# Will this change to a Trainium2 kernel pass its check?

The kernel runs 3 model parts in a row (wan, longf, mobilellm) on the 8 cores of one Trainium2 chip. It is written with Tile and Bass and kept as a source tree under src/, which a build step joins into one file. The check builds it, runs it in the instruction-level simulator with the race detector on, and compares the outputs with a reference. The source before the change passes.

## The change

~~~diff
--- a/src/common/rows.py
+++ b/src/common/rows.py
@@ -2,7 +2,9 @@
 OWN = 80
 def turn_rows(kit, s, dsts, src, banks, ready):
     pe = s.pe
-    for j, dst in enumerate(dsts):
+    for j in range(len(ready)):
+        dst, at = (dsts[j], 0) if len(dsts) > 1 else (dsts[0], 3 * j)
+        out = dst[:, at:at + 3, :]
         p = kit.bank16(banks[j])[:, 0:3 * OWN]
         pe.after(s.dve, ready[j])
         for f in range(3):
@@ -10,7 +12,7 @@
         line = s.act if j % 2 else s.dve
         line.after(pe, pe.did(last))
         view = p.rearrange("p (a b) -> p a b", a=3)
-        line.did(line.engine.activation(dst[:], view, ACT.Copy) if line is s.act else line.engine.tensor_copy(dst[:], view))
+        line.did(line.engine.activation(out, view, ACT.Copy) if line is s.act else line.engine.tensor_copy(out, view))
         s.finish(line, dst, kit.ps[banks[j] // 2])
 def wide_block(src, at, rows=128):
     return src[0:rows, at:at + 128]
--- a/src/longf/rows.py
+++ b/src/longf/rows.py
@@ -110,7 +110,7 @@
         rsqrt(s, st[:, 19:20], st[:, 18:19], "eps6", 1.0 / 1152)
         dve.after(act)
         ready = [dve.did(nc.vector.tensor_scalar(out=sb["m_y"][:, cut], in0=sb["y1"][:, cut], scalar1=st[:, 19:20], scalar2=None, op0=ALU.mult)) for cut in (slice(0, 384), slice(384, 768))]
-        turn_rows(kit, s, [sb["m_ys0"], sb["m_ys1"]], sb["m_y"], (2, 3), ready)
+        turn_rows(kit, s, [sb["m_ys"]], sb["m_y"], (2, 3), ready)
         s.finish(dve, sb["y1"], sb["l_z"], sb["l_x1"], sb["l_gm"], sb["l_bm"], sb["l_stat"], sb["m_y"], kit.ps[0])
         s.finish(act, sb["l_sq"], sb["eps5"], sb["eps6"], sb["y1"])
         s.finish(pe, sb["l_hid"], sb["ident"], sb["ones_sq"], sb["l_brow"], sb["m_y"], sb["heat"], kit.ps[2])
--- a/src/mobilellm/attention.py
+++ b/src/mobilellm/attention.py
@@ -22,10 +22,11 @@
     nc, sb = kit.nc, kit.sb
     with section(kit, "mobilellm projections") as s:
         pe, dve, act = s.pe, s.dve, s.act
-        warm(kit, s, 7, 28)
+        warm(kit, s, 7, 24)
+        copied = []
         for f in range(6):
-            dve.did(nc.vector.tensor_copy(sb["m_xt"][:, f, :, :], token_major(sb[f"m_yt{f // 3}"][:])[:, f % 3, :, :]))
-        pe.after(dve)
+            line, dst, src = (dve, act)[f % 2], sb["m_xt"][:, f, :, :], token_major(sb["m_yt"][:])[:, f, :, :]
+            copied.append((line, line.did(nc.scalar.activation(dst, src, ACT.Copy) if line is act else nc.vector.tensor_copy(dst, src))))
         x = sb["m_xt"][:].rearrange("p f r u -> p f (r u)")
         free, ends = {}, []
         turns = (("m_qa", 0, 128), ("m_k", 256, 128), ("m_qb", 128, 64))
@@ -41,6 +42,8 @@
                 pe.after(dve, free[i - 2])
             at = C.FIRST + 128 * i
             for k in range(C.KT):
+                if i == 0 and k < 6:
+                    pe.after(*copied[k])
                 last = nc.tensor.matmul(p, lhsT=x[:, k % 6, at:at + 128], rhs=sb["m_wqkv"][:, k, :], start=k == 0, stop=k == C.KT - 1)
             act.after(pe, pe.did(last))
             n = act.did(nc.scalar.activation(sb["m_v"][:, i, :], p[:, 256:320], ACT.Copy))
@@ -59,8 +62,8 @@
             else:
                 dve.did(nc.vector.tensor_scalar(out=sb[name][:], in0=src, scalar1=C.SCALE, scalar2=None, op0=ALU.mult))
             s.finish(line, sb[name], kit.ps[(4 + j) // 2])
-        s.finish(dve, sb["m_ra"], sb["m_rb"], sb["m_rot"], sb["m_cos2"], sb["m_sin2"], sb["m_yt0"], sb["m_yt1"], sb["m_xt"], kit.ps[0])
-        s.finish(act, sb["m_v"], kit.ps[0])
+        s.finish(dve, sb["m_ra"], sb["m_rb"], sb["m_rot"], sb["m_cos2"], sb["m_sin2"], sb["m_yt"], sb["m_xt"], kit.ps[0])
+        s.finish(act, sb["m_v"], kit.ps[0], sb["m_yt"], sb["m_xt"])
         s.finish(pe, sb["m_xt"], sb["m_wqkv"], sb["m_rot"], sb["ident"], sb["heat"], kit.ps[3])
 def unit(kit, n):
     sb, (i, h) = kit.sb, divmod(n, 3)
--- a/src/mobilellm/config.py
+++ b/src/mobilellm/config.py
@@ -9,15 +9,15 @@
     ("m_wqkv", [128, KT, 320], BF, "l_up", "m_qkv"), ("m_wffn", [128, KT, 768], BF, "l_out", "m_up"),
     ("m_cos", [128, 4, 32], BF, "l_o", "l_up"), ("m_sin", [128, 4, 32], BF, "l_o", "l_up"),
     ("m_cos2", [128, 4, 64], BF, "l_up", "m_qkv"), ("m_sin2", [128, 4, 64], BF, "l_up", "m_qkv"),
-    ("m_y", [OWN, 768], BF, "l_down", "l_down"), *((f"m_ys{j}", [128, 3, OWN], BF, "l_down", "m_in") for j in range(2)), *((f"m_yt{j}", [128, 8, 3, OWN], BF, "l_down", "m_qkv") for j in range(2)),
+    ("m_y", [OWN, 768], BF, "l_down", "l_down"), ("m_ys", [128, 6, OWN], BF, "l_down", "m_in"), ("m_yt", [128, 8, 6, OWN], BF, "l_down", "m_qkv"),
     ("m_xt", [128, 6, 8, OWN], BF, "m_qkv", "m_qkv"),
     ("m_ra", [128, 2, 256], BF, "m_qkv", "m_qkv"), ("m_rb", [128, 2, 256], BF, "m_qkv", "m_qkv"), ("m_rot", [128, 4, 6, 64], BF, "m_qkv", "m_qkv"),
     ("m_qa", [128, T], BF, "m_qkv", "m_attn"), ("m_qb", [64, T], BF, "m_qkv", "m_attn"), ("m_k", [128, T], BF, "m_qkv", "m_attn"),
     ("m_v", [128, 4, 64], BF, "m_qkv", "m_attn"),
     ("m_mix", [128, 2, 640], BF, "l_up", "m_o"), ("m_mix_all", [128, 16 * OWN + 48], BF, "m_attn", "m_o"),
-    ("m_x1", [OWN, D], F32, "m_o", "m_out"), ("m_sq", [OWN, D], BF, "m_o", "m_o"), ("m_h", [OWN, D], BF, "m_o", "m_o"), *((f"m_hs{j}", [128, 3, OWN], BF, "m_o", "m_up") for j in range(3)),
-    *((f"m_ht{j}", [128, 8, 3, OWN], BF, "m_o", "m_up") for j in range(3)), ("m_sg", [128, 3, T], BF, "m_up", "m_up"), ("m_hid", [128, 3, T], BF, "m_up", "m_down"),
-    *((f"m_part{j}", [128, 3, 640], BF, "m_down", "m_out") for j in range(3)), *((f"m_part_all{j}", [128, 24 * OWN + 48], BF, "m_down", "m_out") for j in range(3)),
+    ("m_x1", [OWN, D], F32, "m_o", "m_out"), ("m_sq", [OWN, D], BF, "m_o", "m_o"), ("m_h", [OWN, D], BF, "m_o", "m_o"), ("m_hs", [128, KT, OWN], BF, "m_o", "m_up"),
+    ("m_ht", [128, 8, KT, OWN], BF, "m_o", "m_up"), ("m_sg", [128, 3, T], BF, "m_up", "m_up"), ("m_hid", [128, 3, T], BF, "m_up", "m_down"),
+    *((f"m_part{j}", [128, 8, 3, OWN], BF, "m_down", "m_out") for j in range(3)), *((f"m_part_all{j}", [128, 24 * OWN + 48], BF, "m_down", "m_out") for j in range(3)),
     *((f"y2_{c}", [OWN, 384], BF, "m_out", "m_out") for c in range(3)), *((f"y2_all{c}", [OWN, 8, 384], BF, "m_out", "m_out") for c in range(3)),
 ]
 def loads(kit):
--- a/src/mobilellm/enter.py
+++ b/src/mobilellm/enter.py
@@ -16,7 +16,7 @@
         s.finish(s.dve, sb["m_cos"], sb["m_sin"], sb["m_cos2"], sb["m_sin2"], sb["m_mix"])
 def spread(kit):
     flat = lambda x, dims: x[:].rearrange(f"{dims} f u -> {dims} (f u)")
-    gather(kit, [(flat(kit.sb[f"m_yt{j}"], "p r"), flat(kit.sb[f"m_ys{j}"], "p")) for j in range(2)], "R p f -> S p R f")
+    gather(kit, [(flat(kit.sb["m_yt"], "p r"), flat(kit.sb["m_ys"], "p"))], "R p f -> S p R f")
 def fold_attention(kit):
     sb = kit.sb
     with section(kit, "mobilellm gain a") as s:
--- a/src/mobilellm/rows.py
+++ b/src/mobilellm/rows.py
@@ -36,18 +36,18 @@
         rsqrt(s, st[:, 4:5], st[:, 3:4], "eps6", 1.0 / C.D)
         dve.after(act)
         ready = [dve.did(nc.vector.tensor_scalar(out=sb["m_h"][:, cut(c)], in0=sb["m_x1"][:, cut(c)], scalar1=st[:, 4:5], scalar2=None, op0=ALU.mult)) for c in range(3)]
-        turn_rows(kit, s, [sb[f"m_hs{j}"] for j in range(3)], sb["m_h"], (3, 4, 5), ready)
+        turn_rows(kit, s, [sb["m_hs"]], sb["m_h"], (3, 4, 5), ready)
         s.finish(dve, sb["m_x1"], sb["y1"], sb["l_stat"], sb["m_h"], kit.ps[0], kit.ps[1])
         s.finish(act, sb["m_sq"], sb["m_x1"], sb["eps6"])
         s.finish(pe, sb["m_mix_all"], sb["m_h"], sb["ident"], sb["heat"], kit.ps[3])
     flat = lambda x, dims: x[:].rearrange(f"{dims} f u -> {dims} (f u)")
-    gather(kit, [(flat(sb[f"m_ht{j}"], "p r"), flat(sb[f"m_hs{j}"], "p")) for j in range(3)], "R p f -> S p R f")
+    gather(kit, [(flat(sb["m_ht"], "p r"), flat(sb["m_hs"], "p"))], "R p f -> S p R f")
 def up(kit):
     nc, sb = kit.nc, kit.sb
     with section(kit, "mobilellm up") as s:
         pe, dve, act = s.pe, s.dve, s.act
         freed = {}
-        warm(kit, s, 4, 24)
+        warm(kit, s, 4, 20)
         for m in range(3):
             banks = [kit.bank(2 * (m % 2) + a) for a in range(2)]
             if m >= 2:
@@ -55,8 +55,8 @@
             for a in range(2):
                 for lo, hi in ((0, 32), (32, 512)):
                     for k in range(C.KT):
-                        w, x = sb["m_wffn"][:, k, 384 * a + 128 * m:384 * a + 128 * m + 128], sb[f"m_ht{k // 3}"]
-                        rhs = x[:, 1, k % 3, 48:80] if hi == 32 else x[:, 2:8, k % 3, :]
+                        w, x = sb["m_wffn"][:, k, 384 * a + 128 * m:384 * a + 128 * m + 128], sb["m_ht"]
+                        rhs = x[:, 1, k, 48:80] if hi == 32 else x[:, 2:8, k, :]
                         last = nc.tensor.matmul(banks[a][:, lo:hi], lhsT=w, rhs=rhs, start=k == 0, stop=k == C.KT - 1)
                 n = pe.did(last)
                 if a == 0:
@@ -66,12 +66,12 @@
             dve.after(act)
             freed[m] = dve.did(nc.vector.tensor_tensor(out=sb["m_hid"][:, m, :], in0=banks[1], in1=sb["m_sg"][:, m, :], op=ALU.mult))
         s.finish(dve, sb["m_hid"], sb["m_sg"], kit.ps[0], kit.ps[1])
-        s.finish(pe, sb["heat"], kit.ps[2], sb["ident"], sb["m_wffn"], *(sb[f"m_ht{j}"] for j in range(3)))
+        s.finish(pe, sb["heat"], kit.ps[2], sb["ident"], sb["m_wffn"], sb["m_ht"])
 def down(kit):
     nc, sb = kit.nc, kit.sb
     with section(kit, "mobilellm down") as s:
         pe, dve, act = s.pe, s.dve, s.act
-        zeroed = {j: s.pool.did(nc.gpsimd.memset(sb[f"m_part{j}"][:, :, 0:C.FIRST], 0.0)) for j in range(3)}
+        zeroed = {j: s.pool.did(nc.gpsimd.memset(sb[f"m_part{j}"][:, 0:2, :, :], 0.0)) for j in range(3)}
         for j in range(3):
             pad(s, s.pool, sb[f"m_part_all{j}"])
         w = [s.weights(f"m_down{i}") for i in range(2)]
@@ -82,9 +82,11 @@
                 pe.after(*freed[m - 4])
             for k in range(3):
                 last = nc.tensor.matmul(p, lhsT=w[k // 2][:, k % 2, 128 * m:128 * m + 128], rhs=sb["m_hid"][:, k, :], start=k == 0, stop=k == 2)
-            line, out = (act, dve)[m % 2], sb[f"m_part{m // 3}"][:, m % 3, C.FIRST:]
+            line, out = (act, dve)[m % 2], sb[f"m_part{m // 3}"][:, :, m % 3, :]
             line.after(pe, pe.did(last))
-            freed[m] = (line, line.did(nc.scalar.activation(out, p, ACT.Copy) if line is act else nc.vector.tensor_copy(out, p)))
+            line.after(s.pool, zeroed[m // 3])
+            for dst, src in ((out[:, 1, 48:80], p[:, 0:32]), (out[:, 2:8, :], p[:, 32:512].rearrange("p (r u) -> p r u", u=OWN))):
+                freed[m] = (line, line.did(nc.scalar.activation(dst, src, ACT.Copy) if line is act else nc.vector.tensor_copy(dst, src)))
             s.finish(line, sb[f"m_part{m // 3}"], n=freed[m][1])
         for j in range(3):
             s.finish(s.pool, sb[f"m_part{j}"], n=zeroed[j])
@@ -93,8 +95,8 @@
         s.finish(act, kit.ps[2], kit.ps[3])
         s.finish(dve, kit.ps[2], kit.ps[3])
         s.finish(pe, sb["m_hid"])
-    dst = [sb[f"m_part_all{j}"][:, 0:24 * OWN].rearrange("p (r m u) -> p r m u", r=8, u=OWN) for j in range(3)]
-    scatter(kit, [(dst[j], sb[f"m_part{j}"][:]) for j in range(3)], "R p m (S u) -> S p R m u")
+    dst = [sb[f"m_part_all{j}"][:, 0:24 * OWN].rearrange("p (r f) -> p r f", r=8) for j in range(3)]
+    scatter(kit, [(dst[j], sb[f"m_part{j}"][:].rearrange("p s m u -> p s (m u)")) for j in range(3)], "R p S f -> S p R f")
 def total(kit):
     nc, sb = kit.nc, kit.sb
     with section(kit, "mobilellm total") as s:
--- a/src/schedule.py
+++ b/src/schedule.py
@@ -37,19 +37,19 @@
     nc = kit.nc
     consts.build(kit)
     begin(kit)
-    mod.first(kit)
+    norm.measure(kit)
     small_loads(kit)
-    nc.scalar.preload_act_table_set(EXP_SET)
     norm.run(kit)
     norm.rope_tables(kit)
     qkv.queries(kit)
     qkv.keys(kit)
     qkv.values(kit)
+    mod.second(kit)
     qkv.turned_keys(kit)
     qkv.turned_queries(kit)
     late_loads(kit)
+    mod.spread(kit)
     w_attention.run(kit)
-    mod.spread(kit)
     output.run(kit)
     query.run(kit)
     cross.run(kit)
--- a/src/wan/config.py
+++ b/src/wan/config.py
@@ -18,8 +18,8 @@
     ("cond_row", [1, 384], BF, "w_mod", "w_mod"), ("cond", [128, 3], BF, "w_mod", "w_attn"),
     ("vec_rows", [90, 128], BF, "w_mod", "w_mod"), ("vecs", [128, 90], F32, "w_mod", "w_up"),
     ("mod_a", [128, 12], F32, "w_mod", "w_mod"), ("mod_a_row", [12, 128], F32, "w_mod", "w_ln"), ("mod_a_rows", [12, 8, 128], F32, "w_mod", "w_ln"),
-    ("mod_b", [128, 24], F32, "w_qkv", "w_qkv"), ("mod_b_row", [24, 128], F32, "w_qkv", "w_attn"), ("mod_b_rows", [24, 8, 128], F32, "w_qkv", "w_mix"),
-    ("gate_rows", [12, 2, 128], BF, "w_mix", "w_o"),
+    ("mod_b", [128, 24], F32, "w_qkv", "w_qkv"), ("mod_b_row", [24, 128], F32, "w_qkv", "w_attn"), ("mod_b_rows", [24, 8, 128], F32, "w_qkv", "w_attn"),
+    ("gate_rows", [12, 2, 128], BF, "w_qkv", "w_attn"),
     ("mod", [128, 72], F32, "w_mod", "w_co"),
     ("mem", [128, D], BF, "w_mod", "w_qkv"), ("mem_t", [128, KT, 128], BF, "w_qkv", "w_qkv"),
     ("mk", [128, G], BF, "w_qkv", "w_qkv"), ("memkv", [128, 6, 128], BF, "w_qkv", "w_attn"),
@@ -41,7 +41,7 @@
     ("prob", [128, 3, 1024], BF, "w_attn", "m_attn"), ("prob_t", [128, 3, 1024], BF, "w_attn", "m_attn"),
     ("diag", [128, 3, 128], BF, "w_attn", "m_attn"), ("att_stat", [128, 16], F32, "w_attn", "m_attn"),
     *((f"mix{h}", [128, 8, 64], BF, "w_attn", "w_mix") for h in range(3)), *((f"mix_all{h}", [128, 8, 64], BF, "w_attn", "w_o") for h in range(3)),
-    ("x_own", [128, D], BF, "w_qkv", "w_o"), ("gate2", [128, D], BF, "w_mix", "w_o"), ("gate5", [128, D], BF, "w_mix", "w_down"),
+    ("x_own", [128, D], BF, "w_qkv", "w_o"), ("gate2", [128, D], BF, "w_attn", "w_o"), ("gate5", [128, D], BF, "w_attn", "w_down"),
     ("x1", [128, D], F32, "w_o", "w_co"), ("x1_b", [128, D], BF, "w_o", "w_o"), *((f"x1_t{c}", [128, 4, 128], BF, "w_o", "w_cq") for c in range(3)),
     ("q2", [128, D], BF, "w_cq", "w_cq"), *((f"q2_t{c}", [128, 4, 128], BF, "w_cq", "w_cross") for c in range(3)), ("cq", [128, 4], F32, "w_cq", "w_cross"),
     ("p2", [128, H, 256], BF, "w_cross", "w_cross"), ("p2_t", [128, 2 * H, 128], BF, "w_cross", "w_cross"),
--- a/src/wan/mod.py
+++ b/src/wan/mod.py
@@ -34,27 +34,29 @@
             out = psum[:, n * t:n * t + n]
             last = kit.nc.tensor.matmul(out, lhsT=rows[:, 2 * g + t, :], rhs=kit.sb["ident_f"][0:n, 0:n], start=g == 0, stop=g == 3)
     return s.pe.did(last)
-def first(kit):
-    nc, sb = kit.nc, kit.sb
-    with section(kit, "wan modulation a") as s:
-        pe, dve, act = s.pe, s.dve, s.act
-        cond, vecs = kit.bank(7)[:, 0:3], kit.bank16(6)[:, 0:90]
-        for k in range(3):
-            last = nc.tensor.matmul(cond[:, k:k + 1], lhsT=sb["cond_row"][0:1, k * 128:k * 128 + 128], rhs=sb["ones_sq"][0:1, 0:1], start=True, stop=True)
-        act.after(pe, pe.did(last))
-        act.did(nc.scalar.activation(sb["cond"][:], cond, ACT.Silu))
-        pe.did(nc.tensor.transpose(vecs, sb["vec_rows"][:, :], sb["ident"][0:90, 0:90]))
-        dve.after(pe)
-        dve.did(nc.vector.tensor_copy(sb["vecs"][:], vecs))
-        s.finish(dve, sb["vecs"])
-        pe.after(act)
-        cols, rows = kit.bank(5)[:, 0:12], kit.bank(4)[0:12, 0:128]
-        partial(kit, s, ["w_mod_a0", "w_mod_a1"], 2, 12, cols)
-        rows_out(kit, s, sb["mod_a"][:], cols, sb["mod_a_row"][:], rows)
-        s.finish(dve, sb["mod_a"], sb["mod_a_row"], kit.ps[3], kit.ps[2])
-        s.finish(pe, sb["cond_row"], sb["vec_rows"], sb["cond"], sb["ident"], sb["ident_f"], sb["ones_sq"])
-        s.finish(act, kit.ps[3])
-    gather(kit, [(sb["mod_a_rows"][:], sb["mod_a_row"][:])], "R p f -> S p R f")
+def vectors(kit, s):
+    nc, sb, (pe, dve, act) = kit.nc, kit.sb, (s.pe, s.dve, s.act)
+    cond, vecs = kit.bank(7)[:, 0:3], kit.bank16(6)[:, 0:90]
+    for k in range(3):
+        last = nc.tensor.matmul(cond[:, k:k + 1], lhsT=sb["cond_row"][0:1, k * 128:k * 128 + 128], rhs=sb["ones_sq"][0:1, 0:1], start=True, stop=True)
+    act.after(pe, pe.did(last))
+    act.did(nc.scalar.activation(sb["cond"][:], cond, ACT.Silu))
+    s.finish(act, kit.ps[3])
+    pe.did(nc.tensor.transpose(vecs, sb["vec_rows"][:, :], sb["ident"][0:90, 0:90]))
+    dve.after(pe)
+    dve.did(nc.vector.tensor_copy(sb["vecs"][:], vecs))
+    s.finish(dve, sb["vecs"], kit.ps[3])
+    pe.after(act)
+    s.finish(pe, sb["cond_row"], sb["vec_rows"], sb["ident"], sb["ones_sq"])
+def first(kit, s):
+    sb = kit.sb
+    cols, rows = kit.bank(5)[:, 0:12], kit.bank(4)[0:12, 0:128]
+    partial(kit, s, ["w_mod_a0", "w_mod_a1"], 2, 12, cols)
+    rows_out(kit, s, sb["mod_a"][:], cols, sb["mod_a_row"][:], rows)
+    s.finish(s.dve, sb["mod_a"], sb["mod_a_row"], kit.ps[2])
+    s.finish(s.pe, sb["cond"], sb["ident_f"])
+def spread_first(kit):
+    gather(kit, [(kit.sb["mod_a_rows"][:], kit.sb["mod_a_row"][:])], "R p f -> S p R f")
 def apply_first(kit, s, psum):
     nc, sb = kit.nc, kit.sb
     add_up(kit, s, sb["mod_a_rows"], psum)
--- a/src/wan/norm.py
+++ b/src/wan/norm.py
@@ -1,9 +1,8 @@
-from src.common.base import ACT, ALU
+from src.common.base import ACT, ALU, EXP_SET
 from src.common.lines import section
 from src.common.norms import moments, normalize, rsqrt, stats
 from src.common.warm import warm
-from src.wan import config as C
-from src.wan.mod import apply_first
+from src.wan import config as C, mod
 from src.wan.tokens import half
 def load(kit, s, piece, engine, pid):
     x = kit.sb[f"x_half{piece}"]
@@ -11,76 +10,79 @@
 def load_rope(kit, s, engine, pid):
     for name in ("cos", "sin"):
         s.load("load_d", kit.sb[name], half(kit.sb[name], kit.ins[f"wan_{name}"], pid % 2, 0, 4), engine)
-def run(kit):
+def tile(kit, i):
+    return kit.sb[f"x_half{i // 2}"][:, i % 2, :]
+def measure(kit):
     nc, sb = kit.nc, kit.sb
-    with section(kit, "wan first norm") as s:
-        pe, dve, act = s.pe, s.dve, s.act
+    with section(kit, "wan modulation a, norm") as s:
+        act, dve = s.act, s.dve
         st = [sb["ln_stat"][:, 21 * i:21 * i + 21] for i in range(C.TILES)]
-        normal, turned, emptied = {}, {}, {}
-        tile = lambda i: sb[f"x_half{i // 2}"][:, i % 2, :]
-        def measure(i):
+        ends = {}
+        def look(i):
             for c in range(3):
-                stats(s, tile(i), st[i], c, 3)
+                stats(s, tile(kit, i), st[i], c, 3)
             moments(s, st[i], 3)
             act.after(dve)
             rsqrt(s, st[i][:, 20:21], st[i][:, 19:20], "eps6")
-        def divide(i, n):
-            dve.after(act, n)
-            normal[i] = normalize(s, tile(i), tile(i), st[i][:, 18:19], st[i][:, 20:21])
+            ends[i] = act.n
+        def divide(i):
+            dve.after(act, ends[i])
+            normalize(s, tile(kit, i), tile(kit, i), st[i][:, 18:19], st[i][:, 20:21])
+        mod.vectors(kit, s)
+        nc.scalar.preload_act_table_set(EXP_SET)
+        warm(kit, s, 2, 8)
+        look(0)
+        look(1)
+        divide(0)
+        divide(1)
+        s.finish(dve, sb["x_half0"])
+        mod.first(kit, s)
+        look(2)
+        look(3)
+        divide(2)
+        divide(3)
+        s.finish(dve, sb["x_half1"])
+        s.finish(act, sb["ln_stat"], sb["eps6"])
+        s.finish(s.pe, sb["heat"], kit.ps[1])
+    mod.spread_first(kit)
+def run(kit):
+    nc, sb = kit.nc, kit.sb
+    with section(kit, "wan norm turned") as s:
+        pe, dve, act = s.pe, s.dve, s.act
+        turned, emptied = {}, {}
         def turn(b, k):
             j = 12 * b + k
             p = kit.bank16(j % 4)[:, 0:256]
             if j >= 4:
                 pe.after(*emptied[j - 4])
             for a in range(2):
-                i = 2 * b + a
-                last = nc.tensor.transpose(p[:, a * 128:(a + 1) * 128], tile(i)[:, k * 128:(k + 1) * 128], sb["ident"][:])
+                last = nc.tensor.transpose(p[:, a * 128:(a + 1) * 128], tile(kit, 2 * b + a)[:, k * 128:(k + 1) * 128], sb["ident"][:])
             turned[j] = pe.did(last)
         def modulate(b, k):
             j = 12 * b + k
             p, out = kit.bank16(j % 4)[:, 0:256], sb[f"h_t{b}"][:, k, :]
             scale, shift = sb["mod"][:, 12 + k:13 + k], sb["mod"][:, k:k + 1]
-            line = (act, dve)[k % 2]
+            line = act if k % 3 == 0 else dve
             line.after(pe, turned[j])
             if line is dve:
                 n = dve.did(nc.vector.tensor_scalar(out=out, in0=p, scalar1=scale, scalar2=shift, op0=ALU.mult, op1=ALU.add))
             else:
                 n = act.did(nc.scalar.activation(out, p, ACT.Identity, scale=scale, bias=shift))
             emptied[j] = (line, n)
-            if k >= C.KT - 2:
+            if k >= C.KT - 3:
                 s.finish(line, sb[f"h_t{b}"])
-        measure(0)
-        a0 = act.n
-        measure(1)
-        divide(0, a0)
-        divide(1, act.n)
         warm(kit, s, 4, 8)
-        ready = apply_first(kit, s, kit.bank(7)[:, 0:24])
+        ready = mod.apply_first(kit, s, kit.bank(7)[:, 0:24])
         act.after(dve, ready)
-        pe.after(dve, normal[1])
-        for k in range(4):
+        for k in range(3):
             turn(0, k)
-        measure(2)
-        a2 = act.n
-        for k in range(C.KT):
-            modulate(0, k)
-            if k + 4 < C.KT:
-                turn(0, k + 4)
-            if k == 5:
-                measure(3)
-                a3 = act.n
-        divide(2, a2)
-        divide(3, a3)
-        pe.after(dve, normal[3])
-        for k in range(C.KT):
-            turn(1, k)
-            if k >= 3:
-                modulate(1, k - 3)
-        for k in range(C.KT - 3, C.KT):
-            modulate(1, k)
+        for j in range(24):
+            modulate(j // 12, j % 12)
+            if j + 3 < 24:
+                turn((j + 3) // 12, (j + 3) % 12)
         s.finish(pe, sb["x_half0"], sb["x_half1"], sb["ident"], sb["ident_f"], sb["mod_a_rows"], sb["heat"], kit.ps[2])
         s.finish(dve, sb["mod"], sb["vecs"], kit.ps[0], kit.ps[1], kit.ps[3])
-        s.finish(act, sb["ln_stat"], sb["eps6"], kit.ps[1], kit.ps[0])
+        s.finish(act, kit.ps[1], kit.ps[0])
 def rope_tables(kit):
     nc, sb = kit.nc, kit.sb
     with section(kit, "wan rotary tables") as s:
--- a/src/wan/qkv.py
+++ b/src/wan/qkv.py
@@ -2,7 +2,7 @@
 from src.common.exchange import gather, swap
 from src.common.lines import section
 from src.common.norms import rsqrt
-from src.wan import config as C, memkv, mod
+from src.wan import config as C, memkv
 from src.wan.bias import bias_row
 QUERIES, KEYS = 0, 1
 def project(kit, s, name, i, psum):
@@ -118,6 +118,5 @@
         s.finish(s.act, sb["memkv"], kit.ps[3])
         s.finish(s.dve, sb["diag8"], sb["diag_m"], sb["rstd"])
         s.finish(s.pe, sb["rot"], sb["mk"], sb["ident"])
-    mod.second(kit)
     memkv.share(kit)
 
~~~

## Review

The diff splits first in src/wan/mod.py into vectors, first and spread_first, and moves the call of mod.second from src/wan/qkv.py to src/schedule.py. This reading of src/wan/mod.py asks which engines, banks and waits partial, rows_out, apply_first and second use, and which tiles second and its neighbours finish.

~~~text
$ cat -n src/wan/mod.py | sed -n '1,80p'
1	from src.common.base import ACT, ALU, BF
2	from src.common.exchange import gather
3	from src.common.lines import section
4	from src.wan import config as C
5	def load(kit, s):
6	    sb, ins, act = kit.sb, kit.ins, kit.nc.scalar
7	    s.load("load_a", sb["cond_row"], [(sb["cond_row"][:], ins["wan_cond"][:, :])], act)
8	    rows, blocks = sb["vec_rows"], lambda x: x.rearrange("(a b) -> a b", b=128)
9	    s.load("load_a", rows, [
10	        (rows[0:72, :], blocks(ins["wan_b_mod"][:])), (rows[72:89, :], blocks(ins["wan_b_up"][0:2176])),
11	        (rows[89:90, :], blocks(ins["wan_b_up"][2112:2240])),
12	    ], act)
13	def partial(kit, s, names, per, blocks, psum):
14	    views = [s.weights(n) for n in names]
15	    for b in range(blocks):
16	        for k in range(3):
17	            w = views[k // per][:, k % per, b * 128:b * 128 + 128]
18	            last = kit.nc.tensor.matmul(psum[:, b:b + 1], lhsT=w, rhs=kit.sb["cond"][:, k:k + 1], start=k == 0, stop=k == 2)
19	    s.pe.did(last)
20	    for n in names:
21	        s.drop(n)
22	def rows_out(kit, s, cols, psum, rows, psum_out):
23	    nc = kit.nc
24	    s.dve.after(s.pe)
25	    s.dve.did(nc.vector.tensor_copy(cols, psum))
26	    s.pe.after(s.dve)
27	    s.pe.did(nc.tensor.transpose(psum_out, cols, kit.sb["ident_f"][:]))
28	    s.dve.after(s.pe)
29	    s.dve.did(nc.vector.tensor_copy(rows, psum_out))
30	def add_up(kit, s, rows, psum):
31	    n = rows.shape[0]
32	    for t in range(2):
33	        for g in range(4):
34	            out = psum[:, n * t:n * t + n]
35	            last = kit.nc.tensor.matmul(out, lhsT=rows[:, 2 * g + t, :], rhs=kit.sb["ident_f"][0:n, 0:n], start=g == 0, stop=g == 3)
36	    return s.pe.did(last)
37	def first(kit):
38	    nc, sb = kit.nc, kit.sb
39	    with section(kit, "wan modulation a") as s:
40	        pe, dve, act = s.pe, s.dve, s.act
41	        cond, vecs = kit.bank(7)[:, 0:3], kit.bank16(6)[:, 0:90]
42	        for k in range(3):
43	            last = nc.tensor.matmul(cond[:, k:k + 1], lhsT=sb["cond_row"][0:1, k * 128:k * 128 + 128], rhs=sb["ones_sq"][0:1, 0:1], start=True, stop=True)
44	        act.after(pe, pe.did(last))
45	        act.did(nc.scalar.activation(sb["cond"][:], cond, ACT.Silu))
46	        pe.did(nc.tensor.transpose(vecs, sb["vec_rows"][:, :], sb["ident"][0:90, 0:90]))
47	        dve.after(pe)
48	        dve.did(nc.vector.tensor_copy(sb["vecs"][:], vecs))
49	        s.finish(dve, sb["vecs"])
50	        pe.after(act)
51	        cols, rows = kit.bank(5)[:, 0:12], kit.bank(4)[0:12, 0:128]
52	        partial(kit, s, ["w_mod_a0", "w_mod_a1"], 2, 12, cols)
53	        rows_out(kit, s, sb["mod_a"][:], cols, sb["mod_a_row"][:], rows)
54	        s.finish(dve, sb["mod_a"], sb["mod_a_row"], kit.ps[3], kit.ps[2])
55	        s.finish(pe, sb["cond_row"], sb["vec_rows"], sb["cond"], sb["ident"], sb["ident_f"], sb["ones_sq"])
56	        s.finish(act, kit.ps[3])
57	    gather(kit, [(sb["mod_a_rows"][:], sb["mod_a_row"][:])], "R p f -> S p R f")
58	def apply_first(kit, s, psum):
59	    nc, sb = kit.nc, kit.sb
60	    add_up(kit, s, sb["mod_a_rows"], psum)
61	    s.dve.after(s.pe)
62	    s.dve.did(nc.vector.tensor_tensor(out=sb["mod"][:, 0:24], in0=psum, in1=sb["vecs"][:, 0:24], op=ALU.add))
63	    s.dve.after(s.dve)
64	    return s.dve.did(nc.vector.tensor_scalar(out=sb["mod"][:, 12:24], in0=sb["mod"][:, 12:24], scalar1=1.0, scalar2=None, op0=ALU.add))
65	def second(kit):
66	    nc, sb = kit.nc, kit.sb
67	    with section(kit, "wan modulation b") as s:
68	        cols, rows = kit.bank(7)[:, 0:24], kit.bank(6)[0:24, 0:128]
69	        partial(kit, s, ["w_mod_b0", "w_mod_b1", "w_mod_b2"], 1, 24, cols)
70	        rows_out(kit, s, sb["mod_b"][:], cols, sb["mod_b_row"][:], rows)
71	        s.finish(s.dve, sb["mod_b"], sb["mod_b_row"], kit.ps[3])
72	        s.finish(s.pe, sb["cond"], sb["ident_f"])
73	    gather(kit, [(sb["mod_b_rows"][:], sb["mod_b_row"][:])], "R p f -> S p R f")
74	def spread(kit):
75	    nc, sb = kit.nc, kit.sb
76	    with section(kit, "wan modulation spread") as s:
77	        pe, dve = s.pe, s.dve
78	        psum = kit.bank(7)[:, 0:48]
79	        add_up(kit, s, sb["mod_b_rows"], psum)
80	        dve.after(pe)
~~~

The result showed that partial runs matmuls, rows_out alternates dve and pe with explicit waits, and apply_first at lines 63-64 orders dve after dve before rewriting mod. Those lines did not show how a section or after counts. The import on line 3 points to src/common/lines.py: what do after, did, finish and section's entry wait for?

~~~text
$ cat -n src/common/lines.py | sed -n '1,80p'
1	from contextlib import contextmanager
2	class Line:
3	    def __init__(self, engine, sem):
4	        self.engine, self.sem, self.n = engine, sem, 0
5	    def did(self, inst, by=1):
6	        inst.then_inc(self.sem, by)
7	        self.n += by
8	        return self.n
9	    def after(self, line, n=None):
10	        self.engine.wait_ge(line.sem, line.n if n is None else n)
11	class Section:
12	    def __init__(self, kit):
13	        nc, sem = kit.nc, kit.sems
14	        self.kit, self.done, self.loaded, self.read, self.groups = kit, {}, {}, {}, {}
15	        self.pe, self.dve, self.act = Line(nc.tensor, sem["pe"]), Line(nc.vector, sem["dve"]), Line(nc.scalar, sem["act"])
16	        self.pool, self.sp = Line(nc.gpsimd, sem["pool"]), Line(nc.sync, sem["sp"])
17	    def finish(self, line, *tensors, n=None):
18	        self.done.setdefault((line.sem, line.n if n is None else n), []).extend(t[:] for t in tensors)
19	    def load(self, group, tensor, parts, engine=None):
20	        engine = engine or self.kit.nc.sync
21	        sem = self.kit.sems[group]
22	        entry = self.groups.setdefault(group, [sem, 0, []])
23	        for dst, src in parts:
24	            engine.dma_start(out=dst, in_=src).then_inc(sem, 16)
25	            entry[1] += 16
26	        entry[2].append(tensor)
27	    def weights(self, name, line=None):
28	        stream = self.kit.stream
29	        slot = stream.slot(name)
30	        if slot in self.loaded:
31	            (line or self.pe).engine.wait_ge(stream.sems[slot], self.loaded[slot])
32	        return stream.get(name)
33	    def drop(self, name, line=None, n=None, hold=False):
34	        stream, line = self.kit.stream, line or self.pe
35	        self.read[stream.slot(name)] = (line, line.n if n is None else n)
36	        stream.release(name)
37	        if not hold:
38	            self.refill()
39	    def refill(self, line=None, n=None):
40	        stream = self.kit.stream
41	        if line:
42	            self.sp.after(line, n)
43	        while (slot := stream.free()) is not None:
44	            if slot in self.read:
45	                self.sp.after(*self.read[slot])
46	            self.loaded[slot] = stream.issue(self.loaded.get(slot, 0))
47	    def prefetch(self, count):
48	        stream = self.kit.stream
49	        for _ in range(count):
50	            slot = stream.free()
51	            self.loaded[slot] = stream.issue()
52	    def keep(self, *names):
53	        stream = self.kit.stream
54	        for name in names:
55	            self.read[stream.slot(name)] = (self.pe, self.pe.n)
56	    def close(self):
57	        stream = self.kit.stream
58	        for slot, (line, n) in self.read.items():
59	            if slot not in self.loaded:
60	                self.finish(line, stream.slots[slot], n=n)
61	        for line in (self.pe, self.dve, self.act, self.pool, self.sp):
62	            if line.n:
63	                self.done.setdefault((line.sem, line.n), [])
64	        for sem, n, tensors in self.groups.values():
65	            self.done.setdefault((sem, n), []).extend(t[:] for t in tensors)
66	        for slot, n in self.loaded.items():
67	            self.done.setdefault((stream.sems[slot], n), []).append(stream.slots[slot][:])
68	@contextmanager
69	def section(kit, name):
70	    s = Section(kit)
71	    with kit.tc.tile_critical(name=name, done=s.done):
72	        yield s
73	        s.close()
~~~

The reading of src/wan/mod.py left the same-engine order open. The changed run in src/wan/norm.py drops the calls to measure(2) and measure(3) that followed apply_first; its import names src/common/norms.py. Which waits do stats, moments, rsqrt and normalize place on dve and act?

~~~text
$ cat -n src/common/norms.py | sed -n '1,50p'
1	from src.common.base import ACT, ALU
2	def rsqrt(s, out, x, eps, scale=1.0):
3	    act = s.act
4	    act.did(act.engine.activation(out, x, ACT.Ln, bias=s.kit.sb[eps][0:x.shape[0], :], scale=scale))
5	    act.after(act)
6	    return act.did(act.engine.activation(out, out, ACT.Exp, scale=-0.5))
7	def stats(s, x, st, c, chunks):
8	    n = x.shape[1] // chunks
9	    return s.dve.did(s.dve.engine.bn_stats(out=st[:, 6 * c:6 * c + 6], in_=x[:, c * n:(c + 1) * n]))
10	def moments(s, st, chunks):
11	    s.dve.after(s.dve)
12	    end = 6 * chunks
13	    return s.dve.did(s.dve.engine.bn_aggr(out=st[:, end:end + 2], in_=st[:, 0:end].rearrange("p (c s) -> p c s", s=6)))
14	def normalize(s, out, x, mean, rstd):
15	    return s.dve.did(s.dve.engine.tensor_scalar(out=out, in0=x, scalar1=mean, scalar2=rstd, op0=ALU.subtract, op1=ALU.mult))
~~~

Section entry on the lines read holds no engine wait, after is a plain wait_ge, and moments at norms.py:11 starts with a wait of dve on dve, which the changed run no longer reaches after apply_first; rsqrt waits act on act. Do the docs say whether one engine's consecutive instructions need a semaphore between write and read?

~~~text
$ grep -rnE 'same engine|same-engine|own engine|in order|in-order|pipelin|race detector|happens.before' docs
(library or docs, not printed)
~~~

Lines 1-73 of lines.py and norms.py gave the waits of the helpers. The diff rewrites much of run in src/wan/norm.py. Where did the old run place dve waits between apply_first and the first dve modulate, and is a wait left there after the change?

~~~text
$ cat -n src/wan/norm.py | sed -n '14,84p'
14	def run(kit):
15	    nc, sb = kit.nc, kit.sb
16	    with section(kit, "wan first norm") as s:
17	        pe, dve, act = s.pe, s.dve, s.act
18	        st = [sb["ln_stat"][:, 21 * i:21 * i + 21] for i in range(C.TILES)]
19	        normal, turned, emptied = {}, {}, {}
20	        tile = lambda i: sb[f"x_half{i // 2}"][:, i % 2, :]
21	        def measure(i):
22	            for c in range(3):
23	                stats(s, tile(i), st[i], c, 3)
24	            moments(s, st[i], 3)
25	            act.after(dve)
26	            rsqrt(s, st[i][:, 20:21], st[i][:, 19:20], "eps6")
27	        def divide(i, n):
28	            dve.after(act, n)
29	            normal[i] = normalize(s, tile(i), tile(i), st[i][:, 18:19], st[i][:, 20:21])
30	        def turn(b, k):
31	            j = 12 * b + k
32	            p = kit.bank16(j % 4)[:, 0:256]
33	            if j >= 4:
34	                pe.after(*emptied[j - 4])
35	            for a in range(2):
36	                i = 2 * b + a
37	                last = nc.tensor.transpose(p[:, a * 128:(a + 1) * 128], tile(i)[:, k * 128:(k + 1) * 128], sb["ident"][:])
38	            turned[j] = pe.did(last)
39	        def modulate(b, k):
40	            j = 12 * b + k
41	            p, out = kit.bank16(j % 4)[:, 0:256], sb[f"h_t{b}"][:, k, :]
42	            scale, shift = sb["mod"][:, 12 + k:13 + k], sb["mod"][:, k:k + 1]
43	            line = (act, dve)[k % 2]
44	            line.after(pe, turned[j])
45	            if line is dve:
46	                n = dve.did(nc.vector.tensor_scalar(out=out, in0=p, scalar1=scale, scalar2=shift, op0=ALU.mult, op1=ALU.add))
47	            else:
48	                n = act.did(nc.scalar.activation(out, p, ACT.Identity, scale=scale, bias=shift))
49	            emptied[j] = (line, n)
50	            if k >= C.KT - 2:
51	                s.finish(line, sb[f"h_t{b}"])
52	        measure(0)
53	        a0 = act.n
54	        measure(1)
55	        divide(0, a0)
56	        divide(1, act.n)
57	        warm(kit, s, 4, 8)
58	        ready = apply_first(kit, s, kit.bank(7)[:, 0:24])
59	        act.after(dve, ready)
60	        pe.after(dve, normal[1])
61	        for k in range(4):
62	            turn(0, k)
63	        measure(2)
64	        a2 = act.n
65	        for k in range(C.KT):
66	            modulate(0, k)
67	            if k + 4 < C.KT:
68	                turn(0, k + 4)
69	            if k == 5:
70	                measure(3)
71	                a3 = act.n
72	        divide(2, a2)
73	        divide(3, a3)
74	        pe.after(dve, normal[3])
75	        for k in range(C.KT):
76	            turn(1, k)
77	            if k >= 3:
78	                modulate(1, k - 3)
79	        for k in range(C.KT - 3, C.KT):
80	            modulate(1, k)
81	        s.finish(pe, sb["x_half0"], sb["x_half1"], sb["ident"], sb["ident_f"], sb["mod_a_rows"], sb["heat"], kit.ps[2])
82	        s.finish(dve, sb["mod"], sb["vecs"], kit.ps[0], kit.ps[1], kit.ps[3])
83	        s.finish(act, sb["ln_stat"], sb["eps6"], kit.ps[1], kit.ps[0])
84	def rope_tables(kit):
~~~

The old run waits dve on dve inside measure(2) at norm.py:63, between apply_first at 58 and the modulates; the diff's run keeps no dve-on-dve wait there. The docs search pointed to docs/trainium-docs/engines/02-vector-engine.md lines 313-354, on same-engine reads and held instructions. Does a tensor_scalar reading a just-written scalar count as held?

~~~text
$ cat -n docs/trainium-docs/engines/02-vector-engine.md | sed -n '311,370p'
(library or docs, not printed)
~~~

The page 02-vector-engine.md reports at line 325 a case measured on trn2 in its default relaxed mode: of two neighbouring DVE ops without a semaphore, the second read a tensor_reduce result, taken as its per-partition scalar, stale. Held, in the model of lines 333-340, turns on start quadrants and not on a just-written value; the dve operands of apply_first and modulate start at partition 0. Does the race detector in lib/concourse check one engine against itself, and where?

~~~text
$ grep -rnE 'race.*(same|engine)|(same.engine|in.order).*(race|order|hazard)|detect_race|RaceDetector' lib/concourse
(library or docs, not printed)
~~~

Hazards opened by the diff so far: dve reading mod scale unwaited; gate2, gate5 and gate_rows placed in earlier phases, and mod_b_rows ended earlier; weight-slot and exchange order of mod.second. Which lines of src/ name those tiles, w_mod_b0 and the phase table?

~~~text
$ grep -rnE 'gate2|gate5|mod_b_rows|gate_rows|w_mod_|m_ys|m_yt|m_ht|m_hs|mod\.(first|second|spread)|norm\.(run|measure)|"w_mix"|memkv\.share' src
src/wan/config.py:16:STAGES = ["w_mod", "w_ln", "w_qkv", "w_attn", "w_mix", "w_o", "w_cq", "w_cross", "w_co", "w_up", "w_down", "w_out"]
src/wan/config.py:21:    ("mod_b", [128, 24], F32, "w_qkv", "w_qkv"), ("mod_b_row", [24, 128], F32, "w_qkv", "w_attn"), ("mod_b_rows", [24, 8, 128], F32, "w_qkv", "w_mix"),
src/wan/config.py:22:    ("gate_rows", [12, 2, 128], BF, "w_mix", "w_o"),
src/wan/config.py:43:    *((f"mix{h}", [128, 8, 64], BF, "w_attn", "w_mix") for h in range(3)), *((f"mix_all{h}", [128, 8, 64], BF, "w_attn", "w_o") for h in range(3)),
src/wan/config.py:44:    ("x_own", [128, D], BF, "w_qkv", "w_o"), ("gate2", [128, D], BF, "w_mix", "w_o"), ("gate5", [128, D], BF, "w_mix", "w_down"),
src/wan/config.py:61:    first = [block(f"w_mod_a{k // 2}", rows(w_a, k, n), (n, D)) for k, n in ((0, 2), (2, 1))]
src/wan/config.py:62:    rest = [block(f"w_mod_b{k}", rows(w_b, k, 1), (1, 2 * D)) for k in range(3)]
src/wan/output.py:15:            dve.did(nc.vector.tensor_tensor(out=sb["x1"][:, cut(c)], in0=kit.bank(c), in1=sb["gate2"][:, cut(c)], op=ALU.mult))
src/wan/output.py:26:        s.finish(dve, sb["x1"], sb["x_own"], sb["gate2"])
src/wan/mod.py:52:        partial(kit, s, ["w_mod_a0", "w_mod_a1"], 2, 12, cols)
src/wan/mod.py:69:        partial(kit, s, ["w_mod_b0", "w_mod_b1", "w_mod_b2"], 1, 24, cols)
src/wan/mod.py:73:    gather(kit, [(sb["mod_b_rows"][:], sb["mod_b_row"][:])], "R p f -> S p R f")
src/wan/mod.py:79:        add_up(kit, s, sb["mod_b_rows"], psum)
src/wan/mod.py:87:            dve.did(nc.vector.tensor_copy(sb["gate_rows"][:, a, :], p))
src/wan/mod.py:89:        s.finish(dve, sb["mod"], sb["gate_rows"], sb["vecs"], kit.ps[2], kit.ps[3])
src/wan/mod.py:90:        s.finish(pe, sb["ident_f"], sb["mod_b_rows"])
src/wan/mod.py:92:    nc.scalar.dma_start(out=line[:, :].rearrange("a (b f) -> b a f", f=128), in_=sb["gate_rows"][:])
src/wan/mod.py:93:    for a, name in enumerate(("gate2", "gate5")):
src/wan/ffn.py:85:            dve.did(nc.vector.tensor_tensor(out=sb["x2g"][:, c * 384:(c + 1) * 384], in0=banks[c], in1=sb["gate5"][:, cut], op=ALU.mult))
src/wan/ffn.py:88:        s.finish(dve, sb["x2g"], y0, sb["x2"], sb["gate5"], kit.ps[2 * half + 1])
src/wan/qkv.py:121:    mod.second(kit)
src/wan/qkv.py:122:    memkv.share(kit)
src/mobilellm/config.py:12:    ("m_y", [OWN, 768], BF, "l_down", "l_down"), *((f"m_ys{j}", [128, 3, OWN], BF, "l_down", "m_in") for j in range(2)), *((f"m_yt{j}", [128, 8, 3, OWN], BF, "l_down", "m_qkv") for j in range(2)),
src/mobilellm/config.py:18:    ("m_x1", [OWN, D], F32, "m_o", "m_out"), ("m_sq", [OWN, D], BF, "m_o", "m_o"), ("m_h", [OWN, D], BF, "m_o", "m_o"), *((f"m_hs{j}", [128, 3, OWN], BF, "m_o", "m_up") for j in range(3)),
src/mobilellm/config.py:19:    *((f"m_ht{j}", [128, 8, 3, OWN], BF, "m_o", "m_up") for j in range(3)), ("m_sg", [128, 3, T], BF, "m_up", "m_up"), ("m_hid", [128, 3, T], BF, "m_up", "m_down"),
src/mobilellm/rows.py:39:        turn_rows(kit, s, [sb[f"m_hs{j}"] for j in range(3)], sb["m_h"], (3, 4, 5), ready)
src/mobilellm/rows.py:44:    gather(kit, [(flat(sb[f"m_ht{j}"], "p r"), flat(sb[f"m_hs{j}"], "p")) for j in range(3)], "R p f -> S p R f")
src/mobilellm/rows.py:58:                        w, x = sb["m_wffn"][:, k, 384 * a + 128 * m:384 * a + 128 * m + 128], sb[f"m_ht{k // 3}"]
src/mobilellm/rows.py:69:        s.finish(pe, sb["heat"], kit.ps[2], sb["ident"], sb["m_wffn"], *(sb[f"m_ht{j}"] for j in range(3)))
src/mobilellm/enter.py:19:    gather(kit, [(flat(kit.sb[f"m_yt{j}"], "p r"), flat(kit.sb[f"m_ys{j}"], "p")) for j in range(2)], "R p f -> S p R f")
src/mobilellm/attention.py:27:            dve.did(nc.vector.tensor_copy(sb["m_xt"][:, f, :, :], token_major(sb[f"m_yt{f // 3}"][:])[:, f % 3, :, :]))
src/mobilellm/attention.py:62:        s.finish(dve, sb["m_ra"], sb["m_rb"], sb["m_rot"], sb["m_cos2"], sb["m_sin2"], sb["m_yt0"], sb["m_yt1"], sb["m_xt"], kit.ps[0])
src/schedule.py:40:    mod.first(kit)
src/schedule.py:43:    norm.run(kit)
src/schedule.py:52:    mod.spread(kit)
src/longf/rows.py:113:        turn_rows(kit, s, [sb["m_ys0"], sb["m_ys1"]], sb["m_y"], (2, 3), ready)
~~~

The search in lib/concourse pointed to race_detector.pyi, class RaceDetector at line 112, but showed no same-engine rule; the src/ search put gate2, gate5 and gate_rows at config.py:22 and 44, w_mod_b0 at 62. Does the detector's stub say that an engine's own write needs a wait before its read?

~~~text
$ cat -n lib/concourse/race_detector.pyi | sed -n '1,74p'
(library or docs, not printed)
~~~

The earlier src/ search pointed to src/wan/config.py lines 16-62 for the moved lifetimes and the weight blocks. What lifetimes surround gate2, gate5 and ln_stat, and does the weight list at 61-62 place w_mod_b before or after the blocks of queries, keys and values?

~~~text
$ cat -n src/wan/config.py | sed -n '10,85p'
10	GROUPED = ("core_a", "core_b")
11	SPEC = {
12	    "wan_w_mod": (GROUPED, None), "wan_cond": (None, GROUPED), "wan_mem": ("hbm", None), "wan_w_up": (None, "hbm"), "wan_b_up": ("hbm",), "wan_w_down": ("hbm", None),
13	    **{f"wan_w_{n}": (None, GROUPED) for n in ("q", "k", "v", "ck", "cv")},
14	    **{f"wan_{n}": (GROUPED,) for n in ("b_q", "b_k", "b_v", "b_ck", "b_cv", "g_qn", "g_kn", "g_ckn")},
15	}
16	STAGES = ["w_mod", "w_ln", "w_qkv", "w_attn", "w_mix", "w_o", "w_cq", "w_cross", "w_co", "w_up", "w_down", "w_out"]
17	BUFFERS = [
18	    ("cond_row", [1, 384], BF, "w_mod", "w_mod"), ("cond", [128, 3], BF, "w_mod", "w_attn"),
19	    ("vec_rows", [90, 128], BF, "w_mod", "w_mod"), ("vecs", [128, 90], F32, "w_mod", "w_up"),
20	    ("mod_a", [128, 12], F32, "w_mod", "w_mod"), ("mod_a_row", [12, 128], F32, "w_mod", "w_ln"), ("mod_a_rows", [12, 8, 128], F32, "w_mod", "w_ln"),
21	    ("mod_b", [128, 24], F32, "w_qkv", "w_qkv"), ("mod_b_row", [24, 128], F32, "w_qkv", "w_attn"), ("mod_b_rows", [24, 8, 128], F32, "w_qkv", "w_mix"),
22	    ("gate_rows", [12, 2, 128], BF, "w_mix", "w_o"),
23	    ("mod", [128, 72], F32, "w_mod", "w_co"),
24	    ("mem", [128, D], BF, "w_mod", "w_qkv"), ("mem_t", [128, KT, 128], BF, "w_qkv", "w_qkv"),
25	    ("mk", [128, G], BF, "w_qkv", "w_qkv"), ("memkv", [128, 6, 128], BF, "w_qkv", "w_attn"),
26	    ("memkv_all", [128, 8, 6, 128], BF, "w_qkv", "w_cross"),
27	    ("brow", [128, D], BF, "w_qkv", "w_down"), ("brow_g", [128, 768], BF, "w_mod", "w_qkv"),
28	    ("g_q", [128, G], BF, "w_mod", "w_qkv"), ("g_k", [128, G], BF, "w_mod", "w_qkv"), ("g_ck", [128, G], BF, "w_mod", "w_qkv"),
29	    ("g_cq", [128, D], BF, "w_qkv", "w_cq"),
30	    *((f"x_half{j}", [128, 2, D], BF, "w_mod", "w_ln") for j in range(2)), ("ln_stat", [128, 84], F32, "w_ln", "w_ln"), *((f"h_t{b}", [128, KT, 256], BF, "w_ln", "w_qkv") for b in range(2)),
31	    ("cos", [128, TILES, 64], BF, "w_mod", "w_ln"), ("sin", [128, TILES, 64], BF, "w_mod", "w_ln"),
32	    ("cos2", [128, TILES, 64, 2], BF, "w_ln", "w_qkv"), ("sin2", [128, TILES, 64, 2], BF, "w_ln", "w_qkv"),
33	    ("raw", [128, 2, G], BF, "w_qkv", "w_qkv"), ("rope_a", [128, 2, G], BF, "w_qkv", "w_qkv"), ("rope_b", [128, 2, G], BF, "w_qkv", "w_qkv"),
34	    ("rot", [128, 2, TILES, G], BF, "w_qkv", "w_qkv"), ("square", [128, 512], BF, "w_qkv", "w_cq"),
35	    ("ssq", [128, 9], F32, "w_qkv", "w_qkv"), ("sum_row", [9, 128], F32, "w_qkv", "w_qkv"), ("sum_rows", [72, 128], F32, "w_qkv", "w_qkv"),
36	    ("rstd", [128, 9], F32, "w_qkv", "w_qkv"), ("stat", [128, 64], F32, "w_cross", "w_co"),
37	    ("diag8", [128, 8, 128], BF, "w_qkv", "w_qkv"), ("diag4", [128, 4, 128], BF, "w_cross", "w_cross"), ("diag_m", [128, 128], BF, "w_qkv", "w_qkv"),
38	    ("k_own", [128, HEADS, 512], BF, "w_qkv", "w_attn"), ("k_oth", [128, HEADS, 512], BF, "w_qkv", "w_attn"),
39	    ("v_own", [128, TILES, G], BF, "w_qkv", "w_attn"), ("v_oth", [128, TILES, G], BF, "w_qkv", "w_attn"),
40	    ("q_t", [128, HEADS, 512], BF, "w_qkv", "w_attn"),
41	    ("prob", [128, 3, 1024], BF, "w_attn", "m_attn"), ("prob_t", [128, 3, 1024], BF, "w_attn", "m_attn"),
42	    ("diag", [128, 3, 128], BF, "w_attn", "m_attn"), ("att_stat", [128, 16], F32, "w_attn", "m_attn"),
43	    *((f"mix{h}", [128, 8, 64], BF, "w_attn", "w_mix") for h in range(3)), *((f"mix_all{h}", [128, 8, 64], BF, "w_attn", "w_o") for h in range(3)),
44	    ("x_own", [128, D], BF, "w_qkv", "w_o"), ("gate2", [128, D], BF, "w_mix", "w_o"), ("gate5", [128, D], BF, "w_mix", "w_down"),
45	    ("x1", [128, D], F32, "w_o", "w_co"), ("x1_b", [128, D], BF, "w_o", "w_o"), *((f"x1_t{c}", [128, 4, 128], BF, "w_o", "w_cq") for c in range(3)),
46	    ("q2", [128, D], BF, "w_cq", "w_cq"), *((f"q2_t{c}", [128, 4, 128], BF, "w_cq", "w_cross") for c in range(3)), ("cq", [128, 4], F32, "w_cq", "w_cross"),
47	    ("p2", [128, H, 256], BF, "w_cross", "w_cross"), ("p2_t", [128, 2 * H, 128], BF, "w_cross", "w_cross"),
48	    *((f"cmix{c}", [128, 4, 128], BF, "w_cross", "w_co") for c in range(3)), ("x2", [128, D], F32, "w_co", "w_down"),
49	    ("x2_h", [128, D], BF, "w_co", "w_co"), *((f"h2{o}{c}", [128, 4, 128], BF, "w_co", "w_up") for c in range(3) for o in ("", "_oth")),
50	    ("hid", [128, HT, 256], BF, "w_up", "w_down"), ("x2g", [128, HALF], F32, "w_down", "w_down"),
51	    *((f"part{i}{o}", [128, HALF], BF, "w_down", "w_down") for i in range(2) for o in ("", "_oth")),
52	    *((f"y0_{h}", [128, HALF], BF, "w_down", "l_o") for h in ("lo", "hi")),
53	]
54	def loads(kit):
55	    ins, out = kit.ins, []
56	    rows = lambda src, k, n: src[k * 128:(k + n) * 128].rearrange("(k p) c -> p k c", p=128)
57	    def grouped(name):
58	        w = ins[f"wan_w_{name}"]
59	        return [block(f"w_{name}{i}", rows(w, 6 * i, 6), (6, G)) for i in range(2)]
60	    w_a, w_b = (ins["wan_w_mod"][:, ds(kit.pid_sp % 2 * n + at, n)] for at, n in ((0, D), (3072, 2 * D)))
61	    first = [block(f"w_mod_a{k // 2}", rows(w_a, k, n), (n, D)) for k, n in ((0, 2), (2, 1))]
62	    rest = [block(f"w_mod_b{k}", rows(w_b, k, 1), (1, 2 * D)) for k in range(3)]
63	    out += first + grouped("q") + grouped("k") + grouped("ck") + grouped("v") + grouped("cv") + rest
64	    w_o = ins["wan_w_o"][:, :].rearrange("(g h p) c -> p g h c", h=3, p=128)
65	    out += [block(f"w_o{i}", w_o[:, i % 2 * 2:i % 2 * 2 + 2, i // 2, :], (2, D)) for i in range(6)]
66	    for name in ("cq", "co"):
67	        out += [block(f"w_{name}{i}", rows(ins[f"wan_w_{name}"], 2 * i, 2), (2, D)) for i in range(6)]
68	    for b, (c, n) in enumerate(UP_BLOCKS):
69	        out += [block(f"w_up{b}_{i}", rows(ins["wan_w_up"], 6 * i, 6)[:, :, c:c + n], (6, n)) for i in range(2)]
70	    w = ins["wan_w_down"]
71	    for half in range(2):
72	        cols = slice(half * HALF, (half + 1) * HALF)
73	        out += [block(f"w_down{half}_{i}", rows(w, 4 * i, 4)[:, :, cols], (4, HALF)) for i in range(4)]
74	        last = lambda view, cols=cols: [(view[:, 0, :], w[2048:2176, cols]), (view[64:128, 1, :], w[2176:2240, cols])]
75	        out.append(Load(f"w_down{half}_4", (2, HALF), last))
76	    assert all(isinstance(x, Load) for x in out)
77	    return out
~~~

The lines read of the stub name RaceCondition and PSUM conflicts, but no rule on an engine that reads its own write. Config line 63 puts w_mod_b after cv; line 30 gives ln_stat only w_ln, while cond_row, vec_rows and mod_a (18-20) end in w_mod, so the merged section now has both live: a new hazard. Where in src/ are BUFFERS placed, and by what rule?

~~~text
$ grep -rnE 'BUFFERS|STAGES|tile_pool|alloc|place|overlap|tile_critical|offset' src
src/wan/config.py:16:STAGES = ["w_mod", "w_ln", "w_qkv", "w_attn", "w_mix", "w_o", "w_cq", "w_cross", "w_co", "w_up", "w_down", "w_out"]
src/wan/config.py:17:BUFFERS = [
src/mobilellm/config.py:7:STAGES = ["m_in", "m_qkv", "m_attn", "m_o", "m_up", "m_down", "m_out"]
src/mobilellm/config.py:8:BUFFERS = [
src/schedule.py:12:FIRST, LAST = wan.STAGES[0], mobilellm.STAGES[-1]
src/schedule.py:108:        rows = [(*r, FIRST, LAST) for r in consts.ROWS] + wan.BUFFERS + longf.BUFFERS + mobilellm.BUFFERS
src/schedule.py:109:        kit.sb = Arena(ctx, nc, rows, wan.STAGES + longf.STAGES + mobilellm.STAGES)
src/schedule.py:111:        kit.sems = {name: tc.alloc_semaphore(name) for name in ("pe", "dve", "act", "pool", "sp", *GROUPS_OF_LOADS)}
src/common/arena.py:10:        out = place(rows, stages, base, far)
src/common/arena.py:14:def place(rows, stages, base, far):
src/common/arena.py:19:    placed, out = [], {}
src/common/arena.py:24:        for offset in sorted({0, *(o + s for o, s, _, _ in placed), *(o - size for o, _, _, _ in placed)}):
src/common/arena.py:25:            if offset < 0 or offset + size > base:
src/common/arena.py:28:            for o, s, a, b in placed:
src/common/arena.py:29:                if o < offset + size and offset < o + s:
src/common/arena.py:32:                best = (gap, offset)
src/common/arena.py:35:        placed.append((best[1], size, lo, hi))
src/common/arena.py:43:            nc.alloc_sbuf_tensor_at(f"ring{i}", [128, SLOT_BYTES // 2], BF, offset=base + i * SLOT_BYTES)
src/common/arena.py:48:            name: nc.alloc_sbuf_tensor_at(name, list(shape), dtype, offset=above + offset)
src/common/arena.py:49:            for name, (offset, shape, dtype) in plan(rows, stages, ARENA_BYTES - RING_SLOTS * SLOT_BYTES).items()
src/common/lines.py:71:    with kit.tc.tile_critical(name=name, done=s.done):
src/common/stream.py:27:        self.sems = [kit.tc.alloc_semaphore(f"slot{i}") for i in range(RING_SLOTS)]
src/longf/config.py:6:STAGES = ["l_in", "l_qkv", "l_attn", "l_o", "l_up", "l_down", "l_out"]
src/longf/config.py:7:BUFFERS = [
src/build.py:3:The modules import each other as usual, by full path: "from src.common.arena import place", "from src.common import arena".
src/build.py:20:    return SRC.parent / (module.replace(".", "/") + ".py")
src/build.py:47:        self.prefix = "" if name == "src.main" else name.removeprefix("src.").replace(".", "_") + "__"
src/build.py:89:            self.edits.append((n.lineno, n.col_offset, n.end_col_offset, new))
src/build.py:95:                self.edit(n.lineno, n.col_offset, n.id, new)
src/build.py:103:                        self.edits.append((a.lineno, a.col_offset, a.end_col_offset, f"{a.name} as {self.prefix}{short}"))
src/build.py:105:                        self.edits.append((a.lineno, a.col_offset, a.end_col_offset, f"{a.name}, {short} as {self.prefix}{short}"))
src/build.py:108:            self.edits.append((n.lineno, n.col_offset, n.end_col_offset, "global " + ", ".join(self.prefix + x for x in n.names)))
src/build.py:112:            self.edit(n.lineno, line.index(n.name.encode(), line.index(b"class " if isinstance(n, ast.ClassDef) else b"def ", n.col_offset) + 4), n.name, self.prefix + n.name)
src/build.py:181:    def place(name):
src/build.py:186:                place(x)
src/build.py:191:            place(name)
src/build.py:195:        where.append((len(out), name.replace(".", "/") + ".py"))
~~~

The search pointed to place in src/common/arena.py lines 14-35, which tests offsets against stage ranges, and to schedule.py:108-109, which feeds it. Which tiles may share bytes, what happens when nothing fits, and does a guard compare the stages with the actual order of use, as ln_stat and gate2 would need?

~~~text
$ cat -n src/common/arena.py | sed -n '1,60p'
1	from src.common.base import BF, F32, U8, nbytes
2	ARENA_BYTES = 206 * 1024
3	RING_SLOTS, SLOT_BYTES = 18, 6144
4	PAD = 64
5	FAR = 5
6	def round_up(n):
7	    return (n + PAD - 1) // PAD * PAD
8	def plan(rows, stages, base):
9	    for far in range(FAR, 0, -1):
10	        out = place(rows, stages, base, far)
11	        if not isinstance(out, str):
12	            return out
13	    raise AssertionError(out)
14	def place(rows, stages, base, far):
15	    at = {s: i for i, s in enumerate(stages)}
16	    size_of = lambda r: round_up(nbytes(r[1], r[2]))
17	    life = lambda r: at[r[4]] - at[r[3]] + 1
18	    todo = sorted(rows, key=lambda r: (life(r) < len(stages), -life(r) * size_of(r), r[0]))
19	    placed, out = [], {}
20	    for name, shape, dtype, first, last in todo:
21	        lo, hi, size = at[first], at[last], round_up(nbytes(shape, dtype))
22	        assert lo <= hi and name not in out, name
23	        best = None
24	        for offset in sorted({0, *(o + s for o, s, _, _ in placed), *(o - size for o, _, _, _ in placed)}):
25	            if offset < 0 or offset + size > base:
26	                continue
27	            gap = far
28	            for o, s, a, b in placed:
29	                if o < offset + size and offset < o + s:
30	                    gap = min(gap, a - hi if a > hi else lo - b)
31	            if gap > 0 and (best is None or gap > best[0]):
32	                best = (gap, offset)
33	        if not best:
34	            return f"{name}: no {size} bytes at {first}..{last}"
35	        placed.append((best[1], size, lo, hi))
36	        out[name] = (best[1], shape, dtype)
37	    return out
38	class Arena:
39	    def __init__(self, ctx, nc, rows, stages):
40	        region = ctx.enter_context(nc.sbuf_tensor("arena", [128, ARENA_BYTES], U8))
41	        base = nc.lookup_mloc(region).addr
42	        self.ring = [
43	            nc.alloc_sbuf_tensor_at(f"ring{i}", [128, SLOT_BYTES // 2], BF, offset=base + i * SLOT_BYTES)
44	            for i in range(RING_SLOTS)
45	        ]
46	        above = base + RING_SLOTS * SLOT_BYTES
47	        self.of = {
48	            name: nc.alloc_sbuf_tensor_at(name, list(shape), dtype, offset=above + offset)
49	            for name, (offset, shape, dtype) in plan(rows, stages, ARENA_BYTES - RING_SLOTS * SLOT_BYTES).items()
50	        }
51	        self.ps = [ctx.enter_context(nc.psum_tensor(f"ps{i}", [128, 1024], F32)) for i in range(4)]
52	    def __getitem__(self, name):
53	        return self.of[name]
~~~

The arena lines showed that tiles share bytes only when their stage ranges do not meet, that a larger gap, counted up to far, is preferred, and that no fit is an assertion; no guard against actual use order appeared in arena.py. Offsets were not computed. The unwaited dve read of mod weighs most. Does the check report it as a race?

## Verdict

1. The change moves measuring and normalizing (stats, moments, rsqrt, normalize) into a section with modulation a; the changed run calls warm, then apply_first, and goes straight to turn and modulate.
2. apply_first (mod.py:62-64) has dve write mod[:, 0:24], wait on itself, then rewrite mod[:, 12:24]; its count is returned as ready. Modulate on dve reads mod[:, 12+k] as a pointer scalar.
3. Before: measure(2) (norm.py:63) stood between; moments begins with dve.after(dve) (norms.py:11), covering ready. Act had act.after(dve, ready).
4. Now: act keeps that wait; dve has none. Its first modulate (k=1) waits for turned[1], a pe count. Turns 0-2 skip the emptied wait (j below 4), and pe waits on no dve count between line 64 and that modulate, so nothing proves that write complete. Section entry adds no wait within (lines.py:69-73).
5. 02-vector-engine.md:325 reports a like case, measured on trn2 in its default relaxed mode: a tensor_reduce result read stale as the per-partition scalar of the DVE op right behind it, without a semaphore. This likely fires. The detector's same-engine rule was not printed; likely it reports.
6. Open: ln_stat (w_ln) is written beside vec_rows and mod_a (w_mod); arena.py:28-31 permits sharing, offsets uncomputed. Open too: fit of gate2 and gate5, mod.second's slots (config.py:63), exchange order, MobileLLM merges. These weigh less.

Forecast: data race.

## The check

~~~text
tile_stack_wan_longf_mobilellm.py: 34 modules, 1990 lines
E   concourse.bass_interp.WorkerRaceCondition: Worker process crashed during simulation: 1 (exit code 1), 2 (exit code 1), 3 (exit code 1), 4 (exit code 1), 5 (exit code 1), 6 (exit code 1), 7 (exit code 1), 8 (exit code 1)
E   Worker 1 raised bass_rust.RaceCondition: Single-core race (core 0)
E   READ(timed_kernel/mod_198) without proper synchronization with prior op WRITE(timed_kernel/mod_198) which is DVE instruction #33, but this READ is only synchronized with DVE instructions through #32.
E   Prior Instruction I-552 : DVE TensorScalarPtr wait:S[dve]>=32 out=[dt.float32@timed_kernel/mod_198_set+12:[[72, 128], [1, 12]]] in=[dt.float32@timed_kernel/mod_198_set+12:[[72, 128], [1, 12]], 1] op0=AluOpType.add reverse0=False op1=AluOpType.bypass reverse1=False apply_transpose=False is_tensor_scalar_addr=False is_scalar_tensor_tensor=False is_tensor_tensor_scan=False negate_second_output=False  update:S[dve]++1 layer=timed_kernel
E   Current Instruction I-565 : DVE TensorScalarPtr wait:S[pe]>=7 out=[dt.bfloat16@timed_kernel/h_t0_141_set+256:[[3072, 128], [1, 256]]] in=[dt.bfloat16@ps0_set+1024:[[2048, 128], [1, 256]], dt.float32@timed_kernel/mod_198_set+13:[[72, 128], [1, 1]], dt.float32@timed_kernel/mod_198_set+1:[[72, 128], [1, 1]]] op0=AluOpType.mult reverse0=False op1=AluOpType.add reverse1=False apply_transpose=False is_tensor_scalar_addr=False is_scalar_tensor_tensor=False is_tensor_tensor_scan=False negate_second_output=False  update:S[dve]++1 layer=timed_kernel
E   Prior WRITE AP: PhysicalAccessPattern(ap=[[72, 128], [1, 12]], offset=12, dtype=dt.float32, dynamic_ap_info=None, memref='timed_kernel/mod_198', memsetref='timed_kernel/mod_198_set', shape_register=None, bass_ap=None)
E   Current READ AP: PhysicalAccessPattern(ap=[[72, 128], [1, 1]], offset=13, dtype=dt.float32, dynamic_ap_info=None, memref='timed_kernel/mod_198', memsetref='timed_kernel/mod_198_set', shape_register=None, bass_ap=None)
E   Shadow view of prior WRITE:214
E   Shadow view of current READ:226
E   Prior Instruction Traceback:
E     File "test_sim_stack_wan_longf_mobilellm.py", line 1161, in test_tile_stack_wan_longf_mobilellm
E       _rtest()
E     File "test_sim_stack_wan_longf_mobilellm.py", line 867, in test_tile_stack_wan_longf_mobilellm
E       _ret = tile_stack_wan_longf_mobilellm_kernel(tc, ins, outs)
E     File "src/main.py:7, in tile_stack_wan_longf_mobilellm_kernel
E       schedule__run(tc, ins, outs)
E     File "src/schedule.py:114, in schedule__run
E       schedule__wan_layer(kit)
E     File "src/schedule.py:42, in schedule__wan_layer
E       wan_norm__run(kit)
E     File "src/wan/norm.py:75, in wan_norm__run
E       ready = wan_mod__apply_first(kit, s, kit.bank(7)[:, 0:24])
E     File "src/wan/mod.py:66, in wan_mod__apply_first
E       return s.dve.did(nc.vector.tensor_scalar(out=sb["mod"][:, 12:24], in0=sb["mod"][:, 12:24], scalar1=1.0, scalar2=None, op0=common_base__ALU.add))
E   Current Instruction Traceback:
E     File "test_sim_stack_wan_longf_mobilellm.py", line 1161, in test_tile_stack_wan_longf_mobilellm
E       _rtest()
E     File "test_sim_stack_wan_longf_mobilellm.py", line 867, in test_tile_stack_wan_longf_mobilellm
E       _ret = tile_stack_wan_longf_mobilellm_kernel(tc, ins, outs)
E     File "src/main.py:7, in tile_stack_wan_longf_mobilellm_kernel
E       schedule__run(tc, ins, outs)
E     File "src/schedule.py:114, in schedule__run
E       schedule__wan_layer(kit)
E     File "src/schedule.py:42, in schedule__wan_layer
E       wan_norm__run(kit)
E     File "src/wan/norm.py:80, in wan_norm__run
E       modulate(j // 12, j % 12)
E     File "src/wan/norm.py:68, in modulate
E       n = dve.did(nc.vector.tensor_scalar(out=out, in0=p, scalar1=scale, scalar2=shift, op0=common_base__ALU.mult, op1=common_base__ALU.add))
E   caused by RuntimeError: in instruction I-565: OpDebugInfo(OpDebugInfoData { op_name: None, tensorizer_id: None, filename: Some("tile_stack_wan_longf_mobilellm.py"), lineno: Some(1610), bass_funcname: Some("wan_norm__run.<locals>.modulate"), kernel_name: Some("test_tile_stack_wan_longf_mobilellm:timed_kernel"), 
E   (The other workers' errors are in this exception's `raised`, and on stderr.)
1 failed
~~~

## Finding the cause

The check reported it as a race: read I-565, dve on mod column 13, is ordered through dve instruction 32 while the write I-552 is number 33. The traceback names src/wan/norm.py lines 75 and 80. What exactly stands between them in the changed file, and is act.after(dve, ready) the wait to extend?

~~~text
$ cat -n src/wan/norm.py | sed -n '13,92p'
13	def tile(kit, i):
14	    return kit.sb[f"x_half{i // 2}"][:, i % 2, :]
15	def measure(kit):
16	    nc, sb = kit.nc, kit.sb
17	    with section(kit, "wan modulation a, norm") as s:
18	        act, dve = s.act, s.dve
19	        st = [sb["ln_stat"][:, 21 * i:21 * i + 21] for i in range(C.TILES)]
20	        ends = {}
21	        def look(i):
22	            for c in range(3):
23	                stats(s, tile(kit, i), st[i], c, 3)
24	            moments(s, st[i], 3)
25	            act.after(dve)
26	            rsqrt(s, st[i][:, 20:21], st[i][:, 19:20], "eps6")
27	            ends[i] = act.n
28	        def divide(i):
29	            dve.after(act, ends[i])
30	            normalize(s, tile(kit, i), tile(kit, i), st[i][:, 18:19], st[i][:, 20:21])
31	        mod.vectors(kit, s)
32	        nc.scalar.preload_act_table_set(EXP_SET)
33	        warm(kit, s, 2, 8)
34	        look(0)
35	        look(1)
36	        divide(0)
37	        divide(1)
38	        s.finish(dve, sb["x_half0"])
39	        mod.first(kit, s)
40	        look(2)
41	        look(3)
42	        divide(2)
43	        divide(3)
44	        s.finish(dve, sb["x_half1"])
45	        s.finish(act, sb["ln_stat"], sb["eps6"])
46	        s.finish(s.pe, sb["heat"], kit.ps[1])
47	    mod.spread_first(kit)
48	def run(kit):
49	    nc, sb = kit.nc, kit.sb
50	    with section(kit, "wan norm turned") as s:
51	        pe, dve, act = s.pe, s.dve, s.act
52	        turned, emptied = {}, {}
53	        def turn(b, k):
54	            j = 12 * b + k
55	            p = kit.bank16(j % 4)[:, 0:256]
56	            if j >= 4:
57	                pe.after(*emptied[j - 4])
58	            for a in range(2):
59	                last = nc.tensor.transpose(p[:, a * 128:(a + 1) * 128], tile(kit, 2 * b + a)[:, k * 128:(k + 1) * 128], sb["ident"][:])
60	            turned[j] = pe.did(last)
61	        def modulate(b, k):
62	            j = 12 * b + k
63	            p, out = kit.bank16(j % 4)[:, 0:256], sb[f"h_t{b}"][:, k, :]
64	            scale, shift = sb["mod"][:, 12 + k:13 + k], sb["mod"][:, k:k + 1]
65	            line = act if k % 3 == 0 else dve
66	            line.after(pe, turned[j])
67	            if line is dve:
68	                n = dve.did(nc.vector.tensor_scalar(out=out, in0=p, scalar1=scale, scalar2=shift, op0=ALU.mult, op1=ALU.add))
69	            else:
70	                n = act.did(nc.scalar.activation(out, p, ACT.Identity, scale=scale, bias=shift))
71	            emptied[j] = (line, n)
72	            if k >= C.KT - 3:
73	                s.finish(line, sb[f"h_t{b}"])
74	        warm(kit, s, 4, 8)
75	        ready = mod.apply_first(kit, s, kit.bank(7)[:, 0:24])
76	        act.after(dve, ready)
77	        for k in range(3):
78	            turn(0, k)
79	        for j in range(24):
80	            modulate(j // 12, j % 12)
81	            if j + 3 < 24:
82	                turn((j + 3) // 12, (j + 3) % 12)
83	        s.finish(pe, sb["x_half0"], sb["x_half1"], sb["ident"], sb["ident_f"], sb["mod_a_rows"], sb["heat"], kit.ps[2])
84	        s.finish(dve, sb["mod"], sb["vecs"], kit.ps[0], kit.ps[1], kit.ps[3])
85	        s.finish(act, kit.ps[1], kit.ps[0])
86	def rope_tables(kit):
87	    nc, sb = kit.nc, kit.sb
88	    with section(kit, "wan rotary tables") as s:
89	        for a in range(2):
90	            s.dve.did(nc.vector.tensor_copy(sb["cos2"][:, :, :, a], sb["cos"][:]))
91	            s.dve.did(nc.vector.tensor_scalar(out=sb["sin2"][:, :, :, a], in0=sb["sin"][:], scalar1=-1.0 if a == 0 else 1.0, scalar2=None, op0=ALU.mult))
92	        s.finish(s.dve, sb["cos"], sb["sin"], sb["cos2"], sb["sin2"])
~~~

Those lines showed that line 76 and the three calls turn(0, 0), turn(0, 1) and turn(0, 2) lie between line 75 and the loop at 79-80, and that line 76 makes act wait for ready while dve does not. Adding dve to that wait keeps the new order of work. Does the check pass with it, or report something further?

The message names mod: I-552, DVE instruction 33, writes columns 12 to 23, and I-565 on DVE reads columns 13 and 1 with only pe>=7 as its wait, ordered through DVE instruction 32. The writer is the last tensor_scalar of apply_first, called at src/wan/norm.py:75; the reader is modulate(0, 1), from line 80 through line 68. Line 76 gives ready to act alone. The dve modulate waits for turned[1], and turn below j=4 makes pe wait for no dve count, so that wait cannot carry write 33. Before the change, measure(2) after apply_first ran moments, whose dve.after(dve) at src/common/norms.py:11 ordered the write. The change moved measuring to an earlier section and so removed that wait.

~~~diff
--- a/src/wan/norm.py
+++ b/src/wan/norm.py
@@ -74,6 +74,7 @@
         warm(kit, s, 4, 8)
         ready = mod.apply_first(kit, s, kit.bank(7)[:, 0:24])
         act.after(dve, ready)
+        dve.after(dve, ready)
         for k in range(3):
             turn(0, k)
         for j in range(24):
~~~

The reported race on mod should disappear, since dve waits for the count of its own last write before the first modulate. The check likely passes; the sharing of bytes by ln_stat, used before its stage, and the moved gate tiles remain open risks.

~~~text
tile_stack_wan_longf_mobilellm.py: 34 modules, 1991 lines
Relative error of output 0 in the simulator: 2.558e-03
Relative error of output 1 in the simulator: 4.765e-03
Relative error of output 2 in the simulator: 6.048e-03
1 passed
~~~

## Why

In the changed run of src/wan/norm.py, apply_first (src/wan/mod.py) ends with a dve instruction that writes mod columns 12 to 23. The first dve modulate, k=1, then reads columns 13 and 1, waiting for turned[1], a pe count. The first three turns skip the emptied wait, so that count does not carry the write; act alone waited for ready. Before the change, measure(2) stood between, and its moments began with dve.after(dve) at src/common/norms.py:11. The check reported a RaceCondition: the read was synchronized through DVE instruction 32, the write was 33. With dve.after(dve, ready) as the one added line, the check passed.

In these runs the dve read of mod failed behind only a pe count not ordered after the dve write, and held where dve also waited for a dve count covering it.

Read before the verdict: src/wan/mod.py:1-80, src/common/lines.py:1-80, src/common/norms.py:1-50, src/wan/norm.py:14-84, docs/trainium-docs/engines/02-vector-engine.md:311-370, lib/concourse/race_detector.pyi:1-74, src/wan/config.py:10-85, src/common/arena.py:1-60.
